# Will this change to a Trainium2 kernel pass its check?

The kernel runs 3 model parts in a row (nemotron, olmoe, olmo) on the 8 cores of one Trainium2 chip. It is written with Tile and Bass and kept as a source tree under src/, which a build step joins into one file. The check builds it, runs it in the instruction-level simulator with the race detector on, and compares the outputs with a reference. The source before the change passes.

## The change

~~~diff
--- a/src/olmo/plan.py
+++ b/src/olmo/plan.py
@@ -22,8 +22,8 @@
     "const": Span(R4, 9216, "e.expand", "o.finish"),
     "small": Span(R6, 5984, "e.expand", "o.finish"),
 }
-SHORT = ("xt", "v", "t", "kt", "et", "mixt", "mt", "hidt", "warm")
-LONG = ("qk", "ss", "col", "rot", "s", "mix", "den", "gain", "y", "x1", "gu", "z", "sum")
+SHORT = ("xt", "qk", "ss", "col", "rot", "v", "t", "kt", "et", "mixt", "mt", "hidt", "warm")
+LONG = ("s", "mix", "den", "gain", "y", "x1", "gu", "z", "sum")
 BANKS = {
     "short": (0, 1, 2), **dict.fromkeys(SHORT, "short"),
     "long": (3, 4, 5, 6, 7), **dict.fromkeys(LONG, "long"),
--- a/src/olmo/scores.py
+++ b/src/olmo/scores.py
@@ -6,14 +6,14 @@
     L.kt_slots = [area.slots(NT, [128, NJ, 128], BF16, "kt") for area in (L.sb.kt_even, L.sb.kt_odd)]
     L.kt = [keys_transpose(L, g) for g in range(NT)]
 def all_scores(L):
-    open_scores(L)
+    for g in range(NT, NG):
+        if g == 2 * NT - 1:
+            finish_qk(L)
+        L.kt.append(keys_transpose(L, g))
+        if g % NT == NT - 1:
+            scores(L, g // NT - 1)
+    scores(L, NR - 1)
     project_v(L)
-    for rnd in range(1, NR):
-        L.kt += [keys_transpose(L, g) for g in range(NT * rnd, NT * (rnd + 1))]
-        if rnd == 1:
-            finish_qk(L)
-        scores(L, rnd - 1)
-    scores(L, NR - 1)
 def keys_transpose(L, g):
     kt = next(L.kt_slots[g // NT % 2])
     in_banks(L, "kt", kt[:], 4 if g == NG - 1 else 8, transposed(L, L.w["k_past"][g]), BF16)
--- a/src/olmo/values.py
+++ b/src/olmo/values.py
@@ -3,15 +3,18 @@
 from src.common.norms import times
 from src.common.pe import accumulate, by_dve, in_banks, transposed
 from src.common.softmax import exp_rows
-from src.olmo.config import B, GP, HD, HL, NG, NJ1, PAIRS, SCALE
+from src.olmo.config import B, GP, HD, HL, NG, NJ, NJ1, PAIRS, SCALE
 def mix(L, meanwhile):
     softmax(L)
     transpose_weights(L)
+    L.ps_mix = L.ps("mix", [128, PAIRS])
     for g in range(NG):
-        weighted_values(L, g)
+        weighted_values(L, g, L.w["v_past"][g], range(NJ), start=g == 0, stop=False)
         if g == 3:
             denominators(L)
             meanwhile()
+    for g in range(NG):
+        weighted_values(L, g, [L.v_new[:, g, :]], [NJ], start=False, stop=True)
     mix_to_rows(L)
 def softmax(L):
     nc, tile = L.nc, L.sb.weights.tile
@@ -42,12 +45,10 @@
     nc.tensor.matmul(ps[:], L.c.ones_f[:], diag[:], start=True, stop=True)
     L.rden = tile([128, PAIRS], F32, "rden")
     nc.vector.tensor_copy(L.rden[:], ps[:])
-def weighted_values(L, g):
-    if g == 0:
-        L.ps_mix = L.ps("mix", [128, PAIRS])
+def weighted_values(L, g, values, slots, **flags):
     cols = slice(g * GP, (g + 1) * GP)
-    values = [*L.w["v_past"][g], L.v_new[:, g, :]]
-    accumulate(L.nc, L.ps_mix[:, cols], ((v, L.et[:, j, cols]) for j, v in enumerate(values)))
+    pairs = ((v, L.et[:, j, cols]) for v, j in zip(values, slots))
+    accumulate(L.nc, L.ps_mix[:, cols], pairs, skip_group_check=True, **flags)
 def mix_to_rows(L):
     nc, tile = L.nc, L.sb.weights.tile
     mt = tile([128, HL, B], BF16, "mixt")
--- a/src/schedule.py
+++ b/src/schedule.py
@@ -16,7 +16,7 @@
 from src.olmo.mlp import mlp
 from src.olmo.plan import BANKS as O_BANKS
 from src.olmo.project import project as o_project
-from src.olmo.scores import all_scores, first_keys
+from src.olmo.scores import all_scores, first_keys, open_scores
 from src.olmo.values import mix
 from src.olmoe import attend as e_attend
 from src.olmoe import finish as e_finish
@@ -85,13 +85,14 @@
         o_loads.load_cache(o, e.y_moves)
         e_finish.finish(e, o.x_halves)
         enter("o.start")
+        o_prepare.build_rotation(o)
         first_keys(o)
+        open_scores(o)
         o_qkv.take_x(o)
         o_qkv.project_qk(o)
         e_finish.collect(e)
 def olmo(enter, e, o, p):
     with o.xchg.block("olmo", o_qkv.make_room(o), o_finish.TRANSFERS):
-        o_prepare.build_rotation(o)
         o_qkv.rotate_qk(o)
         enter("o.attend")
         all_scores(o)
~~~

## Review

This look asks which memory spans and PSUM banks src/olmo/plan.py sets and between which phases they live.

~~~text
$ cat -n src/olmo/plan.py | sed -n '1,60p'
1	from src.common.arena import LOW, MID, R2, R3, R4, R5, R6, SIDE, Span
2	from src.common.base import KIB
3	AREAS = {
4	    "w_qkv": Span(MID, 24 * KIB, "e.down", "o.attend"),
5	    "keys_first": Span(MID + 24 * KIB, 16 * KIB, "e.down", "o.attend"),
6	    "keys": Span(MID + 40 * KIB, 32 * KIB, "e.finish", "o.attend"),
7	    "values": Span(LOW, 48 * KIB, "e.finish", "o.values"),
8	    "w_o": Span(MID, 8 * KIB, "o.values", "o.project"),
9	    "gate_up": Span(MID + 8 * KIB, 64 * KIB, "o.values", "o.mlp"),
10	    "w_down": Span(LOW, 32 * KIB, "o.project", "o.mlp"),
11	    "sums": Span(R2 + 10272, 384, "e.gather", "o.attend"),
12	    "shared": Span(R3, 9216, "o.start", "o.finish"),
13	    "shared_late": Span(R2, 6176, "o.start", "o.finish"),
14	    "x_halves": Span(SIDE + 24 * KIB, 8 * KIB, "e.gather", "o.start"),
15	    "x": Span(R2 + 6176, 4096, "o.start", "o.mlp"),
16	    "work": Span(R5, 5632, "o.start", "o.values"),
17	    "kt_even": Span(LOW + 48 * KIB, 16 * KIB, "o.start", "o.attend"),
18	    "kt_odd": Span(SIDE + 16 * KIB, 16 * KIB, "o.attend", "o.attend"),
19	    "weights": Span(LOW + 48 * KIB, 16 * KIB, "o.values", "o.values"),
20	    "mlp": Span(SIDE + 8 * KIB, 24 * KIB, "o.project", "o.finish"),
21	    "rows": Span(LOW + 32 * KIB, 10 * KIB, "o.mlp", "o.finish"),
22	    "const": Span(R4, 9216, "e.expand", "o.finish"),
23	    "small": Span(R6, 5984, "e.expand", "o.finish"),
24	}
25	SHORT = ("xt", "v", "t", "kt", "et", "mixt", "mt", "hidt", "warm")
26	LONG = ("qk", "ss", "col", "rot", "s", "mix", "den", "gain", "y", "x1", "gu", "z", "sum")
27	BANKS = {
28	    "short": (0, 1, 2), **dict.fromkeys(SHORT, "short"),
29	    "long": (3, 4, 5, 6, 7), **dict.fromkeys(LONG, "long"),
30	}
~~~

The change reorders all_scores. This look asks what src/olmo/scores.py does in open_scores and scores, and which tiles and slots they use.

~~~text
$ cat -n src/olmo/scores.py | sed -n '1,70p'
1	from src.common.base import BF16
2	from src.common.pe import in_banks, transposed
3	from src.olmo.config import NG, NJ, NR, NT
4	from src.olmo.qkv import finish_qk, project_v
5	def first_keys(L):
6	    L.kt_slots = [area.slots(NT, [128, NJ, 128], BF16, "kt") for area in (L.sb.kt_even, L.sb.kt_odd)]
7	    L.kt = [keys_transpose(L, g) for g in range(NT)]
8	def all_scores(L):
9	    open_scores(L)
10	    project_v(L)
11	    for rnd in range(1, NR):
12	        L.kt += [keys_transpose(L, g) for g in range(NT * rnd, NT * (rnd + 1))]
13	        if rnd == 1:
14	            finish_qk(L)
15	        scores(L, rnd - 1)
16	    scores(L, NR - 1)
17	def keys_transpose(L, g):
18	    kt = next(L.kt_slots[g // NT % 2])
19	    in_banks(L, "kt", kt[:], 4 if g == NG - 1 else 8, transposed(L, L.w["k_past"][g]), BF16)
20	    return kt
21	def open_scores(L):
22	    L.ps_s = [L.ps("s", [128, 512 if k < 4 else 128]) for k in range(5)]
23	    a = L.mask_a[:].rearrange("p s i -> p (s i)")
24	    for k, ps in enumerate(L.ps_s):
25	        b = L.mask_b[:, :4] if k < 4 else L.mask_b[:, 4:]
26	        for t in range(NT):
27	            L.nc.tensor.matmul(ps[32 * t : 32 * t + 32, :], a, b, start=True, stop=False)
28	def scores(L, rnd):
29	    last = rnd == NR - 1
30	    for k, ps in enumerate(L.ps_s):
31	        for t in range(NT):
32	            g = NT * rnd + t
33	            cols = L.kt[g][:, 4 * k : 4 * k + 4, :] if k < 4 else L.kt_new[:, g]
34	            L.nc.tensor.matmul(ps[32 * t : 32 * t + 32, :], L.qm[:, rnd, t, :], cols, start=False, stop=last)
~~~

The change also splits the mix sum. This look asks how src/olmo/values.py accumulates the weighted values in PSUM before the change.

~~~text
$ cat -n src/olmo/values.py | sed -n '1,75p'
1	from src.common.base import ALU, AXIS, BF16, F32
2	from src.common.exchange import SLOTS
3	from src.common.norms import times
4	from src.common.pe import accumulate, by_dve, in_banks, transposed
5	from src.common.softmax import exp_rows
6	from src.olmo.config import B, GP, HD, HL, NG, NJ1, PAIRS, SCALE
7	def mix(L, meanwhile):
8	    softmax(L)
9	    transpose_weights(L)
10	    for g in range(NG):
11	        weighted_values(L, g)
12	        if g == 3:
13	            denominators(L)
14	            meanwhile()
15	    mix_to_rows(L)
16	def softmax(L):
17	    nc, tile = L.nc, L.sb.weights.tile
18	    mx = tile([128, 5], F32, "mx")
19	    for k, ps in enumerate(L.ps_s):
20	        nc.vector.tensor_reduce(mx[:, k : k + 1], ps[:], AXIS.X, ALU.max)
21	    m, nb = tile([128, 1], F32, "m"), tile([128, 1], F32, "nb")
22	    nc.vector.tensor_reduce(m[:], mx[:], AXIS.X, ALU.max)
23	    times(nc, nb[:], m[:], -SCALE)
24	    L.e = tile([128, NJ1 * 128], BF16, "e")
25	    L.sums = tile([128, 5], F32, "sums")
26	    for k, ps in enumerate(L.ps_s):
27	        e = L.e[:, 512 * k : 512 * k + (512 if k < 4 else 128)]
28	        exp_rows(nc, e, ps[:], nb[:], L.sums[:, k : k + 1], scale=SCALE)
29	def transpose_weights(L):
30	    L.et = L.sb.weights.tile([128, NJ1, PAIRS], BF16, "et")
31	    blocks = [L.e[:, 128 * j : 128 * (j + 1)] for j in range(NJ1)]
32	    transpose = transposed(L, blocks, L.perm[:].rearrange("p s t i -> p (s t i)"))
33	    in_banks(L, "et", L.et[:], (NJ1 + 1) // 2, transpose, BF16, by_dve(L))
34	def denominators(L):
35	    nc, tile = L.nc, L.sb.weights.tile
36	    den = tile([128, 1], F32, "den")
37	    nc.vector.tensor_reduce(den[:], L.sums[:], AXIS.X, ALU.add)
38	    nc.vector.reciprocal(den[:], den[:])
39	    diag = tile([128, PAIRS], F32, "diag_den")
40	    times(nc, diag[:], L.perm_f[:].rearrange("p s t i -> p (s t i)"), den[:])
41	    ps = L.ps("den", [128, PAIRS])
42	    nc.tensor.matmul(ps[:], L.c.ones_f[:], diag[:], start=True, stop=True)
43	    L.rden = tile([128, PAIRS], F32, "rden")
44	    nc.vector.tensor_copy(L.rden[:], ps[:])
45	def weighted_values(L, g):
46	    if g == 0:
47	        L.ps_mix = L.ps("mix", [128, PAIRS])
48	    cols = slice(g * GP, (g + 1) * GP)
49	    values = [*L.w["v_past"][g], L.v_new[:, g, :]]
50	    accumulate(L.nc, L.ps_mix[:, cols], ((v, L.et[:, j, cols]) for j, v in enumerate(values)))
51	def mix_to_rows(L):
52	    nc, tile = L.nc, L.sb.weights.tile
53	    mt = tile([128, HL, B], BF16, "mixt")
54	    nc.vector.tensor_tensor(
55	        mt[:], L.ps_mix[:].rearrange("p (b h) -> p h b", h=HL), L.rden[:].rearrange("p (b h) -> p h b", h=HL), ALU.mult
56	    )
57	    L.a_mine = tile([B, HL * HD], BF16, "a_mine")
58	    rows = L.a_mine[:].rearrange("b (h e) -> b h e", h=HL)
59	    in_banks(L, "mixt", rows, HL, transposed(L, [mt[:, h, :] for h in range(HL)]), BF16, by_dve(L))
60	    L.xchg.gather(L.a_all[:], L.a_mine[:], SLOTS)
~~~

The change moves calls in src/schedule.py. This look asks in which phase and block build_rotation and first_keys stand.

~~~text
$ cat -n src/schedule.py | sed -n '80,125p'
80	        o_prepare.make_constants(o)
81	        enter("e.down")
82	        o_loads.load_first(o)
83	        e_down(e)
84	        enter("e.finish")
85	        o_loads.load_cache(o, e.y_moves)
86	        e_finish.finish(e, o.x_halves)
87	        enter("o.start")
88	        first_keys(o)
89	        o_qkv.take_x(o)
90	        o_qkv.project_qk(o)
91	        e_finish.collect(e)
92	def olmo(enter, e, o, p):
93	    with o.xchg.block("olmo", o_qkv.make_room(o), o_finish.TRANSFERS):
94	        o_prepare.build_rotation(o)
95	        o_qkv.rotate_qk(o)
96	        enter("o.attend")
97	        all_scores(o)
98	        enter("o.values")
99	        o_loads.load_out_gate_up(o)
100	        mix(o, lambda: e_finish.store(e, o.xn[:]))
101	        enter("o.project")
102	        o_project(o)
103	        enter("o.mlp")
104	        mlp(o)
105	        enter("o.finish")
106	        o_finish.finish(o)
107	        p.settle(read=(o.row_b,), written=(o.ss_mine, o.a_mine, o.b_mine, o.z_mine, o.d_mine, o.v_new))
~~~

src/olmo/scores.py shows open_scores taking five s tiles and reading mask_a and mask_b. This look asks which PSUM tiles, SBUF tiles and engines src/olmo/qkv.py uses in project_qk, rotate_qk, finish_qk and project_v.

~~~text
$ cat -n src/olmo/qkv.py | sed -n '1,80p'
1	from src.common.base import ACT, ALU, BF16, F32, N_CORES
2	from src.common.constants import clear
3	from src.common.norms import inverse_sqrt, share_sums, totals_along
4	from src.common.pe import accumulate, in_banks
5	from src.olmo.config import B, D, DC, GP, HD, HL, NG, NL, NR, NT, ROW, ROWS2, SG
6	def make_early_room(L):
7	    L.x_halves = L.sb.x_halves.tile([B, 2 * D], BF16, "x_halves")
8	    L.ss_all = L.sb.sums.tile([N_CORES, 2 * B], F32, "ss_all")
9	    return L.x_halves, L.ss_all
10	def make_room(L):
11	    tile, late = L.sb.shared.tile, L.sb.shared_late.tile
12	    L.a_all = tile([B, N_CORES, NL], BF16, "a_all")
13	    L.b_all = tile([B, N_CORES, ROW], F32, "b_all")
14	    L.z_all = late([B, N_CORES, NL], BF16, "z_all")
15	    L.d_all = late([ROWS2, 4, ROW], F32, "d_all")
16	    clear(L.nc, L.d_all)
17	    L.v_dram = L.nc.dram_tensor("v_new_rows", [B, NL], BF16)
18	    return L.a_all, L.b_all, L.z_all, L.d_all
19	def take_x(L):
20	    nc, x = L.nc, L.x_halves
21	    L.xt = L.sb.work.tile([128, DC, B], BF16, "xt")
22	    def both_halves(ps, c):
23	        accumulate(nc, ps, ((x[:, D * t + c : D * (t + 1) : DC], L.c.ident[:B, :B]) for t in range(2)))
24	    in_banks(L, "xt", L.xt[:], DC // 2, both_halves)
25	    L.xn = L.sb.x.tile([B, D], BF16, "xn")
26	    nc.vector.tensor_tensor(L.xn[:], x[:, 0:D], x[:, D : 2 * D], ALU.add)
27	def project_qk(L):
28	    nc, work = L.nc, L.sb.work.tile
29	    L.ps_qk = L.ps("qk", [128, 2 * HL, B])
30	    for t, name in enumerate(("w_q", "w_k")):
31	        for h in range(HL):
32	            pairs = ((w[:, h * HD : (h + 1) * HD], L.xt[:, c, :]) for c, w in enumerate(L.w[name]))
33	            accumulate(nc, L.ps_qk[:, HL * t + h, :], pairs)
34	    sq = work([128, 2 * HL, B], BF16, "sq")
35	    nc.scalar.activation(sq[:], L.ps_qk[:], ACT.Square)
36	    ps_ss = L.ps("ss", [1, 2, B])
37	    accumulate(nc, ps_ss[:], ((L.c.ones[:, 0:1], sq[:, h :: HL, :]) for h in range(HL)))
38	    L.ss_mine = share_sums(L, L.ss_all, ps_ss[:].rearrange("o t b -> o (t b)"), L.sb.work, nc.vector.tensor_copy)
39	def rotate_qk(L):
40	    nc, work = L.nc, L.sb.work.tile
41	    qkg = work([128, 2 * HL, B], F32, "qkg")
42	    nc.vector.tensor_tensor(qkg[:], L.ps_qk[:], L.gqk.unsqueeze(2).to_broadcast([128, 2 * HL, B]), ALU.mult)
43	    ps = L.ps("rot", [128, 2 * HL, B])
44	    nc.tensor.matmul(ps[:], L.rot[:], qkg[:], start=True, stop=True)
45	    L.qk_rot = work([128, 2 * HL, B], F32, "qk_rot")
46	    nc.scalar.copy(L.qk_rot[:], ps[:])
47	def project_v(L):
48	    nc = L.nc
49	    ps_v = L.ps("v", [B, NL])
50	    accumulate(nc, ps_v[:], ((L.xt[:, c, :], w) for c, w in enumerate(L.w["w_v"])))
51	    vn = L.sb.work.tile([B, NL], BF16, "vn")
52	    nc.scalar.copy(vn[:], ps_v[:])
53	    nc.gpsimd.dma_start(out=L.v_dram[:, :], in_=vn[:])
54	    src = L.v_dram.rearrange("b n -> (b n)").rearrange("(g i e) -> i g e", g=NG, i=GP)
55	    nc.gpsimd.dma_start(out=L.v_new[0:128:SG, :, :], in_=src)
56	def finish_qk(L):
57	    nc, work = L.nc, L.sb.work.tile
58	    ps_t = L.ps("t", [128, 2, B])
59	    totals_along(L, ps_t[:].rearrange("p t b -> p (t b)"), L.ss_all[:])
60	    r = work([128, 2, B], F32, "r_qk")
61	    inverse_sqrt(nc, r[:], ps_t[:], L.eps, 1.0 / D)
62	    factor = lambda t: r[:, t, :].unsqueeze(2).to_broadcast([128, B, HL])
63	    heads = lambda t: L.qk_rot[:, HL * t : HL * (t + 1), :].rearrange("p h b -> p b h")
64	    qt = work([128, B, HL], BF16, "qt")
65	    nc.vector.tensor_tensor(qt[:], heads(0), factor(0), ALU.mult)
66	    q = qt[:].rearrange("p b h -> p (b h)").rearrange("p (s t i) -> p s t i", s=NR, t=NT)
67	    for s in range(NR):
68	        nc.vector.tensor_copy(L.qm[:, s, :, GP * s : GP * (s + 1)], q[:, s])
69	    new = L.kt_new[:].rearrange("p g i s -> p (g i) s")[:, :, 0].rearrange("p (b h) -> p b h", h=HL)
70	    nc.vector.tensor_tensor(new, heads(1), factor(1), ALU.mult)
~~~

The change to src/olmo/values.py passes flags to accumulate with start only for group 0. This look asks how accumulate, in_banks and transposed in src/common/pe.py treat flags, banks and tiles.

~~~text
$ cat -n src/common/pe.py | sed -n '1,80p'
1	from src.common.base import ACT, ALU, F32, bcast_mid
2	def accumulate(nc, out, pairs, start=True, stop=True, each=None, **how):
3	    pairs = list(pairs)
4	    for i, (lhsT, rhs) in enumerate(pairs):
5	        last = nc.tensor.matmul(
6	            out, lhsT=lhsT, rhs=rhs, start=start and i == 0, stop=stop and i == len(pairs) - 1, **how
7	        )
8	        if each:
9	            each(last)
10	    return last
11	def side_by_side(nc, out, width, pairs, start=True, stop=True):
12	    for i, (lhsT, rhs) in enumerate(pairs):
13	        nc.tensor.matmul(
14	            out[:, i * width : (i + 1) * width], lhsT=lhsT, rhs=rhs, start=start and i == 0, stop=stop,
15	            skip_group_check=True,
16	        )
17	def copy_by(nc, k):
18	    return nc.scalar.copy if k % 2 else nc.vector.tensor_copy
19	def in_banks(L, name, out, size, fill, dtype=F32, move=None):
20	    n = out.shape[1]
21	    for k, at in enumerate(range(0, n, size)):
22	        part = out[:, at : min(at + size, n)]
23	        ps = L.ps(name, list(part.shape), dtype)
24	        for i in range(part.shape[1]):
25	            fill(ps[:, i], at + i)
26	        if move:
27	            last = move(k, part, ps[:])
28	        else:
29	            last = copy_by(L.nc, k)(out=part, in_=ps[:])
30	        first = last if at == 0 else first
31	    return first
32	def transposed(L, blocks, ident=None):
33	    ident = L.c.ident[:] if ident is None else ident
34	    return lambda ps, i: L.nc.tensor.transpose(ps, blocks[i], ident)
35	def move_scaled(nc, k, out, ps, gain):
36	    if k % 2 == 0:
37	        return nc.vector.tensor_tensor(out=out, in0=ps, in1=bcast_mid(gain, out.shape[2]), op=ALU.mult)
38	    for j in range(out.shape[1]):
39	        last = nc.scalar.activation(out=out[:, j], in_=ps[:, j], func=ACT.Copy, scale=gain[:, j : j + 1])
40	    return last
41	def times_gain(L, gain, size):
42	    return lambda k, out, ps: move_scaled(L.nc, 0, out, ps, gain[:, size * k : size * (k + 1)])
43	def by_dve(L):
44	    return lambda _, out, ps: L.nc.vector.tensor_copy(out, ps)
45	def row_to_all(nc, ps, row, ones):
46	    nc.tensor.matmul(ps, lhsT=ones, rhs=row, start=True, stop=True)
47	def spread_rows(nc, ps, rows, spread):
48	    accumulate(nc, ps, ((spread[:, j], rows[:, j]) for j in range(8)))
49	def keep_warm(L, n, bank="warm", behind=None):
50	    if not n:
51	        return
52	    nc, zeros, cols = L.nc, L.c.zeros, L.warm_cols
53	    ps = L.ps(bank)
54	    if behind is not None:
55	        k = behind.shape[0]
56	        nc.tensor.matmul(ps[:, :8], lhsT=zeros[:k, :128], rhs=behind, start=True, stop=True)
57	    for _ in range(n):
58	        nc.tensor.matmul(ps[:, 0:cols], lhsT=zeros[:, 0:128], rhs=zeros[:, 0:cols], start=True, stop=True)
~~~

src/olmo/plan.py shows spans by phase. This look asks what happens in src/common/arena.py when a tile is taken earlier than its span.

~~~text
$ cat -n src/common/arena.py | sed -n '1,80p'
1	from collections import Counter
2	from contextlib import contextmanager
3	from itertools import combinations
4	from types import SimpleNamespace
5	from typing import NamedTuple
6	from src.common.base import BF16, F32, KIB, bytes_of
7	from src.common.stages import STAGES
8	SBUF_BYTES = 212832
9	BANK_BYTES = 2 * KIB
10	LOW = 0
11	MID = 64 * KIB
12	SIDE = 128 * KIB
13	R0 = 160 * KIB
14	R1 = R0 + 2560
15	R2 = R1 + 4096
16	R3 = R2 + 12288
17	R4 = R3 + 9216
18	R5 = R4 + 9216
19	R6 = R5 + 5632
20	class Span(NamedTuple):
21	    at: int
22	    size: int
23	    first: str
24	    last: str
25	    def holds(self, stage):
26	        return STAGES.index(self.first) <= STAGES.index(stage) <= STAGES.index(self.last)
27	    def meets(self, other):
28	        bytes_meet = self.at < other.at + other.size and other.at < self.at + self.size
29	        return bytes_meet and (self.holds(other.first) or other.holds(self.first))
30	class Area:
31	    def __init__(self, arena, name, span):
32	        self.arena, self.name, self.span, self.next = arena, name, span, 0
33	    def tile(self, shape, dtype, name, at=None):
34	        start = self.next if at is None else at
35	        end = start + bytes_of(shape, dtype)
36	        self.next = max(self.next, end)
37	        assert end <= self.span.size, f"{self.name}: {name} ends {end - self.span.size} bytes too late"
38	        assert self.span.holds(self.arena.now), f"{self.name} is not there in {self.arena.now}"
39	        return self.arena.sbuf.tile(shape, dtype, name=name, offset=self.span.at + start)
40	    def slots(self, n, shape, dtype, name):
41	        for turn in range(1 << 30):
42	            yield self.tile(shape, dtype, name, at=turn % n * bytes_of(shape, dtype))
43	class Banks:
44	    def __init__(self, arena, plan):
45	        self.arena, self.plan, self.turns = arena, plan, Counter()
46	        for name in plan:
47	            assert isinstance(plan[name], int) or self._ring(name), f"{name} has no banks"
48	    def _ring(self, name):
49	        while isinstance(self.plan[name], str):
50	            name = self.plan[name]
51	        return name
52	    def __call__(self, name, shape=None, dtype=F32):
53	        ring = self._ring(name)
54	        bank = self.plan[ring]
55	        if not isinstance(bank, int):
56	            bank = bank[self.turns[ring] % len(bank)]
57	            self.turns[ring] += 1
58	        shape = shape or [128, BANK_BYTES // (2 if dtype == BF16 else 4)]
59	        return self.arena.psum.tile(shape, dtype, name=f"ps_{name}", offset=BANK_BYTES * bank)
60	class Arena:
61	    def __init__(self, sbuf, psum, plans):
62	        self.sbuf, self.psum, self.plans, self.now = sbuf, psum, plans, STAGES[0]
63	        spans = {f"{layer}.{name}": span for layer, plan in plans.items() for name, span in plan.items()}
64	        for name, span in spans.items():
65	            assert span.at % 32 == 0 and span.at + span.size <= SBUF_BYTES, f"{name} is outside SBUF"
66	        for (a, one), (b, other) in combinations(spans.items(), 2):
67	            assert not one.meets(other), f"{a} and {b} share bytes in one stage"
68	    def enter(self, stage):
69	        assert STAGES.index(stage) >= STAGES.index(self.now), f"{stage} comes before {self.now}"
70	        self.now = stage
71	    def areas(self, layer):
72	        return SimpleNamespace(**{k: Area(self, f"{layer}.{k}", span) for k, span in self.plans[layer].items()})
73	@contextmanager
74	def open_arena(tc, plans):
75	    with tc.tile_pool(name="sbuf", bufs=1) as sbuf, tc.psum_pool(name="psum", bufs=1) as psum:
76	        yield Arena(sbuf, psum, plans)
~~~

The ring in src/common/arena.py gives each layer its own turn counter over shared banks. src/olmo/scores.py uses NT, NG and NR. This look asks for their values, and for B, HL, DC and PAIRS, which fix the turns of the short ring and the order of rounds.

~~~text
$ cat -n src/olmo/config.py | sed -n '1,50p'
1	from src.common.base import EVERY
2	B = 48
3	D = 2048
4	DC = D // 128
5	HL = 2
6	HD = 128
7	S = 256
8	NL = HL * HD
9	FL = 1024
10	FB = FL // 128
11	PAIRS = B * HL
12	GP = 8
13	NG = PAIRS // GP
14	SG = 128 // GP
15	NJ = S // SG
16	NJ1 = NJ + 1
17	EPS = 1e-06
18	SCALE = 0.088388348
19	NT = 4
20	NR = NG // NT
21	NEG = -(2.0**100)
22	ROW = NL // 2 + 2
23	ROWS2 = 64 + B
24	def input_shard_spec():
25	    cols = (None, EVERY)
26	    return {
27	        "w_q": cols,
28	        "w_k": cols,
29	        "w_v": cols,
30	        "g_qn": (EVERY,),
31	        "g_kn": (EVERY,),
32	        "k_past": (None, EVERY, None, None),
33	        "v_past": (None, EVERY, None, None),
34	        "w_o": cols,
35	        "g_a2": (EVERY,),
36	        "w_gate": cols,
37	        "w_up": cols,
38	        "w_down": (EVERY, None),
39	        "g_m2": (EVERY,),
40	    }
~~~

src/olmo/values.py now starts only group 0 of the mix tile and leaves the columns of the other groups with start false. This look asks where the docs state what start clears in a bank.

~~~text
$ grep -rnE 'start=|zero region|pending|skip_group_check|accumulation group' docs
(library or docs, not printed)
~~~

The grep pointed to docs/trainium-docs/memories/02-psum.md, lines 105 to 173, for start, bits and the group check; the page says start clears a whole bank per quadrant. This look asks what 02-psum.md says about start false on columns without an open group.

~~~text
$ cat -n docs/trainium-docs/memories/02-psum.md | sed -n '124,175p'
(library or docs, not printed)
~~~

psum.md lines 156 to 157 describe an idiom for groups with disjoint columns, with the group check skipped: of all matmuls in one bank and quadrant, the one issued earliest carries start=True and the groups after it open with start=False. This look asks where the docs say whether Tile orders matmuls of one bank whose columns do not overlap.

~~~text
$ grep -rnE '(Tile|scheduler|tracker|depend).{0,160}(bank|start=True|has_written|disjoint)|(bank|disjoint|start=True).{0,160}(Tile |scheduler|tracker|dependenc)' docs
(library or docs, not printed)
~~~

The grep pointed to 02-tile.md line 303: Tile puts two accesses to one bank inside one tensor in order, unless both are matmuls or PE transposes. So that rule does not keep the start of group 0 first. src/olmo/scores.py gives the s tiles banks 3 to 7 in the new order. This look asks where src/olmo takes each PSUM tile, to see whether any long tile besides den falls between s, mix and mix_to_rows.

~~~text
$ grep -rnE 'L\.ps\(|in_banks\(|build_gains|project_v|open_scores' src/olmo
src/olmo/values.py:33:    in_banks(L, "et", L.et[:], (NJ1 + 1) // 2, transpose, BF16, by_dve(L))
src/olmo/values.py:41:    ps = L.ps("den", [128, PAIRS])
src/olmo/values.py:47:        L.ps_mix = L.ps("mix", [128, PAIRS])
src/olmo/values.py:59:    in_banks(L, "mixt", rows, HL, transposed(L, [mt[:, h, :] for h in range(HL)]), BF16, by_dve(L))
src/olmo/mlp.py:16:    L.ps_gu = [L.ps("gu", [128, HC]) for _ in range(2)]
src/olmo/mlp.py:24:    L.ps_z = [[L.ps("z", [128, 512]) for _ in range(2)] for _ in range(2)]
src/olmo/mlp.py:43:    in_banks(L, "hidt", L.hidt[half][:], FH, transposed(L, blocks, L.c.ident[:B, :B]), BF16, move)
src/olmo/project.py:6:from src.olmo.prepare import build_gains
src/olmo/project.py:16:    build_gains(L)
src/olmo/project.py:28:    in_banks(L, "mt", mt[:], DC // 2, transpose, BF16)
src/olmo/project.py:29:    ps = [L.ps("y", [128, 128])[64 * n : 64 * n + B, :] for n in range(2)]
src/olmo/project.py:40:    L.ps_x1 = [L.ps("x1", [128, DC // 2, B]) for _ in range(2)]
src/olmo/finish.py:31:    tiles = [L.ps("sum", [128, 128]) for _ in range(2)]
src/olmo/scores.py:4:from src.olmo.qkv import finish_qk, project_v
src/olmo/scores.py:9:    open_scores(L)
src/olmo/scores.py:10:    project_v(L)
src/olmo/scores.py:19:    in_banks(L, "kt", kt[:], 4 if g == NG - 1 else 8, transposed(L, L.w["k_past"][g]), BF16)
src/olmo/scores.py:21:def open_scores(L):
src/olmo/scores.py:22:    L.ps_s = [L.ps("s", [128, 512 if k < 4 else 128]) for k in range(5)]
src/olmo/prepare.py:43:    ps = L.ps("col", [128, 6])
src/olmo/prepare.py:54:def build_gains(L):
src/olmo/prepare.py:55:    ps = L.ps("gain", [B, 2, NL])
src/olmo/qkv.py:24:    in_banks(L, "xt", L.xt[:], DC // 2, both_halves)
src/olmo/qkv.py:29:    L.ps_qk = L.ps("qk", [128, 2 * HL, B])
src/olmo/qkv.py:36:    ps_ss = L.ps("ss", [1, 2, B])
src/olmo/qkv.py:43:    ps = L.ps("rot", [128, 2 * HL, B])
src/olmo/qkv.py:47:def project_v(L):
src/olmo/qkv.py:49:    ps_v = L.ps("v", [B, NL])
src/olmo/qkv.py:58:    ps_t = L.ps("t", [128, 2, B])
~~~

The last grep showed that in src/olmo long tiles run s, mix, den before project.py takes gain, and the rule at 02-tile.md line 303 leaves out pairs of matmuls.

## Verdict

1. The change moves col, qk, ss and rot to banks 0-2, issues the rotation and the masks earlier and project_v after the scores, and splits the mix sum.
2. Banks: the five s tiles take 3-7, mix then 3, den 4; the grep of src/olmo shows no other long tile before project.py. In the short ring col is turn 0, kt 1-8, xt 9-10, qk 11, ss 12, rot 13: banks 2, 0, 1 differ, and qk is read before turn 14.
3. Key slots: NT is 4, NR 3. scores(0) is traced at g=7, before g=8 reuses kt_even; finish_qk precedes it.
4. SBUF: w_qkv, work and const hold in the new stages by plan.py; work gets the same tiles. v_new uses GpSimd DMAs. The order after scheduling was not seen.
5. Heaviest risk: group 0 alone has start=True. It clears the bits of the whole bank, so the first matmul of each other group overwrites and the v_new pass adds. The same-bank rule of 02-tile.md leaves out pairs of matmuls; the traced order likely stands. This stays open, weighed low.
6. With the group check skipped, the reads of mix come after all its matmuls. The kernel likely passes.

Forecast: passes.

## The check

~~~text
tile_stack_nemotron_olmoe_olmo.py: 49 modules, 2601 lines
Relative error of output 0 in the simulator: 6.282e-03
Relative error of output 1 in the simulator: 7.243e-03
Relative error of output 2 in the simulator: 8.837e-03
1 passed
~~~

## What the pass rests on

Outputs 0 to 2 matched, and no wrong clearing of the mix bank showed. The question now is whether the single start in group 0 is what keeps the partial sums until the v_new matmuls add to them.

start=g == 0 guards the has_written bits of the whole mix bank: one clear at group 0, then every group keeps its bits until the second loop. With start=True in each of the 12 groups, a later group clears the bits of the earlier ones. Their v_new matmuls, with start=False, then overwrite the sums over v_past instead of adding to them. skip_group_check=True opts these matmuls out of the group check, so the kernel should end with wrong values in output 2 and no error from the simulator.

~~~diff
--- a/src/olmo/values.py
+++ b/src/olmo/values.py
@@ -9,7 +9,7 @@
     transpose_weights(L)
     L.ps_mix = L.ps("mix", [128, PAIRS])
     for g in range(NG):
-        weighted_values(L, g, L.w["v_past"][g], range(NJ), start=g == 0, stop=False)
+        weighted_values(L, g, L.w["v_past"][g], range(NJ), start=True, stop=False)
         if g == 3:
             denominators(L)
             meanwhile()
~~~

Likely wrong values: the build and the run should finish, outputs 0 and 1 should keep their errors of 6.282e-03 and 7.243e-03, and output 2 should miss the reference by far more than 8.837e-03.

~~~text
tile_stack_nemotron_olmoe_olmo.py: 49 modules, 2601 lines
Relative error of output 0 in the simulator: 6.282e-03
Relative error of output 1 in the simulator: 7.243e-03
Relative error of output 2 in the simulator: 5.634e-01
E   AssertionError: relative error 5.633703e-01 > 2e-2 in output 2
E   assert 0.5633702963222512 < 0.02
1 failed
~~~

## Why

In src/olmo/values.py the changed kernel sums all twelve groups in one mix tile, with start=True on the first matmul of group 0 alone. By memories/02-psum.md, a start=True matmul clears the has_written bits of its whole 2 KiB bank on the quadrants it writes; with start=False, a set bit means add and a clear bit means overwrite. So the v_new matmuls add to the sums over v_past. With start=True in every group, later starts clear earlier groups' bits, and output 2 missed by 5.634e-01 instead of 8.837e-03. The runs do not isolate the bank moves, the later project_v, or what keeps group 0's start first. In traced order, the versions that passed had no other group's start between a group's first and last matmul in the mix tile; the version that failed had.

Read before the verdict: src/olmo/plan.py:1-60, src/olmo/scores.py:1-70, src/olmo/values.py:1-75, src/schedule.py:80-125, src/olmo/qkv.py:1-80, src/common/pe.py:1-80, src/common/arena.py:1-80, src/olmo/config.py:1-50, docs/trainium-docs/memories/02-psum.md:124-175.
